# Will this change to a Trainium2 kernel pass its check?

The kernel runs 3 model parts in a row (nomic, lumina, bloom560) on the 8 cores of one Trainium2 chip. It is written with Tile and Bass and kept as a source tree under src/, which a build step joins into one file. The check builds it, runs it in the instruction-level simulator with the race detector on, and compares the outputs with a reference. The source before the change passes.

## The change

~~~diff
--- a/src/common/glu.py
+++ b/src/common/glu.py
@@ -24,10 +24,12 @@
     banks[1].give(mark)
     s.give(mark)
     return mark
-def first_tiles(core, banks, tiles, parts, silu):
+def first_tiles(core, banks, tiles, parts, silu, between=lambda: None):
     pe, at = core.nc.tensor, [0] * len(tiles)
     slots = [[banks.next(), banks.next()] for _ in tiles]
     for n, (marks, rhs, width, which) in enumerate(parts):
+        if n == 1:
+            between()
         early = marks if len(marks) == len(rhs) else ()
         for m in marks[len(early):]:
             m.wait(pe)
--- a/src/lumina/ffn.py
+++ b/src/lumina/ffn.py
@@ -5,6 +5,7 @@
 from src.common.sems import Ring, Slot
 from src.common.topology import NEAR
 from src.lumina.config import BLOCK, EARLY, FT, KD, NEXT, PAIR
+from src.lumina.out_proj import OUT, TURNED
 class Units:
     def __init__(self, core):
         t = core.t
@@ -56,7 +57,7 @@
     t = core.t
     parts = [(marks, [t[name][:, k, :] for k in range(KD)], columns, tiles) for marks, name, columns, tiles in (
         (ready, "l_h2T_own", BLOCK, range(4)), ((came,), "l_h2T", BLOCK, range(4)), ((next_came,), "l_h2b", NEXT, range(2, 4)))]
-    first_tiles(core, core.banks.ring(4, 5, 6, 7, 0, 1, 2, 3), [_tile(core, units, m) for m in FIRST], parts, core.l_silu)
+    first_tiles(core, core.banks.ring(*TURNED, *OUT), [_tile(core, units, m) for m in FIRST], parts, core.l_silu)
     _spent(core, units, 2)
     _spent(core, units, 0)
 def hidden(core, units, tiles, between=lambda: None):
--- a/src/lumina/flow.py
+++ b/src/lumina/flow.py
@@ -51,7 +51,9 @@
     b_cache.values(core, core.now())
     att.guard(fork, [turned])
     gates = [partial(l_out.gate, core, k) for ks in l_att.ORDER for k in ks]
-    scaled = att.run(l_att.UNITS, valued, [[], gates[0:5], [], gates[5:10], gates[10:]], on_dve=(0, 2), late=(2, [turned]))
+    for f in gates[:3]:
+        f()
+    scaled = att.run(l_att.UNITS, valued, [[], gates[3:5], [], gates[5:9], gates[9:]], on_dve=(0, 2), late=(2, [turned]))
     arrived, attended = l_att.send(core, exchange, scaled), core.now()
     x2 = l_out.project(core, arrived)
     projected = core.pe.mark()
--- a/src/lumina/fold.py
+++ b/src/lumina/fold.py
@@ -5,9 +5,9 @@
 from src.lumina.config import KD, KX
 PARTS = ((slice(0, 2), PAIR, 0), (slice(0, 2), SINGLE, 256), (slice(2, 3), slice(0, 192), 384))
 class Fold:
-    FIRST = 4
-    def __init__(self, core, came):
-        self.core, self.came = core, came
+    FIRST = 5
+    def __init__(self, core):
+        self.core = core
         self.ring = Ring(Slot(core.t["l_fold"][:, i, :, :]) for i in range(2))
     def between(self, m):
         core = self.core
--- a/src/lumina/mod.py
+++ b/src/lumina/mod.py
@@ -2,19 +2,17 @@
 from src.lumina.config import KD, MODS
 def condition(core):
     return core.on_act(core.t["l_scond"][:, :], core.params.col("l_cond", 0, KD), "Silu", (core.params.ready,))
-def matvec(core, tiles, ready):
+def matvec(core, ps, ready):
     t, pe = core.t, core.nc.tensor
     core.stream.need(pe, "l_wmod")
     ready.wait(pe)
-    ps = core.banks.slot[6].take(pe)
-    for m in tiles:
+    for m in range(MODS):
         inst = accumulate(core, ps[:, m:m + 1], [(t["l_wmod"][:, k, 128 * m:128 * (m + 1)], t["l_scond"][:, k:k + 1]) for k in range(KD)])
     return core.pe.by(inst)
-def share(core, exchange, done):
+def share(core, exchange, ps, done):
     t, v = core.t, core.nc.vector
     done.wait(v)
-    mark = core.dve.by(v.tensor_add(t["l_modc"][:, :], core.banks.slot[6].view[:, 0:MODS], core.params.col("l_b_mod", 0, MODS)))
-    core.banks.slot[6].give(mark)
+    mark = core.dve.by(v.tensor_add(t["l_modc"][:, :], ps[:, 0:MODS], core.params.col("l_b_mod", 0, MODS)))
     def moves(r):
         return [(to, t["l_modT"][:, r, :], t["l_modc"][:, :]) for to in range(8)]
     return exchange.post("l_mod", moves, [mark])
--- a/src/nomic/ffn.py
+++ b/src/nomic/ffn.py
@@ -12,13 +12,14 @@
         dests.append((cols, lambda view, a=first, n=n: view.rearrange("p (i j) -> p i j", j=BLOCK)[:, :, a:a + n]))
     cols = slice(128 * m, 128 * (m + 1))
     return [*([t[name][:, k, cols] for k in range(KD)] for name in ("n_wg", "n_wu")), dests]
-def hidden(core, ready, came, between):
+def hidden(core, ready, came, waiting, between):
     t, pe = core.t, core.nc.tensor
     core.stream.need(pe, "n_wg", "n_wu")
     core.glu_banks = core.banks.ring(4, 5, 6, 7)
     silu = Ring(Slot(t["n_silu"][:, i, :]) for i in range(2))
     parts = [(marks, [t["n_x1T"][:, s, k, :] for k in range(KD)], BLOCK, range(FIRST)) for s, marks in enumerate((ready, (came,)))]
-    mark = first_tiles(core, core.banks.ring(4, 5, 6, 7, 0, 1, 2, 3), [_tile(core, m) for m in range(FIRST)], parts, silu)
+    spare = core.banks.slot[3].view[:, UNIT:]
+    mark = first_tiles(core, core.banks.ring(4, 5, 6, 7, 0, 1, 2, 3), [_tile(core, m) for m in range(FIRST)], parts, silu, lambda: waiting(spare))
     rhs = [t["n_x1T"][:, :, k, :] for k in range(KD)]
     for m in range(FIRST, FT):
         mark = tile(core, *_tile(core, m)[:2], rhs, UNIT, silu, _tile(core, m)[2])
--- a/src/nomic/flow.py
+++ b/src/nomic/flow.py
@@ -91,7 +91,7 @@
     small(core)
     l_in.modulation(core)
     att.guard(fork, [])
-    arrived = n_att.send(core, exchange, att.run(n_att.UNITS, [valued], on_dve=range(5)))
+    arrived = n_att.send(core, exchange, att.run(n_att.UNITS, [valued], on_dve=range(4)))
     core.stream.quiet(arrived[-1])
     l_in.projections(core)
     tiles = n_out.begin(core, arrived)
@@ -99,9 +99,7 @@
     core.params.ready.wait(act)
     scond = l_mod.condition(core)
     core.pin_table()
-    l_mod.matvec(core, range(5), scond)
     tiles = n_out.project(core, tiles, arrived)
-    product = l_mod.matvec(core, range(5, 9), scond)
     marks = n_out.normalize(core, tiles)
     came = n_out.send(core, exchange, marks)
     core.stream.quiet(came)
@@ -109,9 +107,10 @@
     l_in.tables(core)
     core.l_units = l_ffn.Units(core)
     core.l_units.fetch([("d", 0), ("d", 1), ("g", 1)], core.now())
-    mod_came = l_mod.share(core, exchange, product)
     x1 = n_out.natural(core)
-    fold = l_fold.Fold(core, mod_came)
+    fold = l_fold.Fold(core)
+    def modulate(columns):
+        fold.came = l_mod.share(core, exchange, columns, l_mod.matvec(core, columns, scond))
     def between(m):
         fold.between(m)
         if m == 8:
@@ -122,7 +121,7 @@
             l_prep.turn(core, core.banks.ring(0, 1), core.l_spread)
         if m == 11:
             core.l_bounded = l_bound.decide(core, core.banks.slot[2], core.l_bounded)
-    hid = n_ffn.hidden(core, marks, came, between)
+    hid = n_ffn.hidden(core, marks, came, modulate, between)
     b_cache.load_keys(core, [core.pe.mark()])
     fed = core.pe.mark()
     main_came = n_ffn.sibling(core, exchange, hid)
~~~

## Review

The diff moves the modulation matvec of src/lumina/mod.py from bank slot 6 to a spare view of bank slot 3 inside the first feed-forward tiles. This look reads src/common/glu.py: in which order do first_tiles take, fill and give the banks, and where does the new between hook fall?

~~~text
$ cat -n src/common/glu.py | sed -n '1,75p'
1	from src.common.mm import accumulate
2	def tile(core, gate, up, rhs, width, silu, dests, between=lambda: None):
3	    pe = core.nc.tensor
4	    banks, done = [core.glu_banks.next(), core.glu_banks.next()], []
5	    for bank, weights in zip(banks, (gate, up)):
6	        ps = bank.take(pe)[:, 0:width]
7	        shaped = ps if len(rhs[0].shape) == 2 else ps.rearrange("p (a b) -> p a b", b=rhs[0].shape[-1])
8	        pairs = list(zip(weights, rhs))
9	        half = len(pairs) // 2
10	        accumulate(core, shaped, pairs[:half], stop=False)
11	        between()
12	        done.append(core.pe.by(accumulate(core, shaped, pairs[half:], start=False)))
13	        between()
14	    return _activate(core, banks, done, width, silu, dests)
15	def _activate(core, banks, done, width, silu, dests):
16	    v, s = core.nc.vector, silu.next()
17	    s.take(core.nc.scalar)
18	    act = core.on_act(s.view[:, 0:width], banks[0].view[:, 0:width], "Silu", (done[0],))
19	    banks[0].give(act)
20	    done[1].wait(v)
21	    act.wait(v)
22	    for out, pick in dests:
23	        mark = core.dve.by(v.tensor_mul(out, pick(s.view[:, 0:width]), pick(banks[1].view[:, 0:width])))
24	    banks[1].give(mark)
25	    s.give(mark)
26	    return mark
27	def first_tiles(core, banks, tiles, parts, silu):
28	    pe, at = core.nc.tensor, [0] * len(tiles)
29	    slots = [[banks.next(), banks.next()] for _ in tiles]
30	    for n, (marks, rhs, width, which) in enumerate(parts):
31	        early = marks if len(marks) == len(rhs) else ()
32	        for m in marks[len(early):]:
33	            m.wait(pe)
34	        for i in which:
35	            done = []
36	            for lhsT, bank in zip(tiles[i], slots[i]):
37	                ps = (bank.view if at[i] else bank.take(pe))[:, at[i]:at[i] + width]
38	                for k, operands in enumerate(zip(lhsT, rhs)):
39	                    if early:
40	                        early[k].wait(pe)
41	                    inst = accumulate(core, ps, [operands], start=k == 0, stop=k == len(rhs) - 1)
42	                done.append(core.pe.by(inst))
43	            at[i] += width
44	            if not any(i in later for *_, later in parts[n + 1:]):
45	                mark = _activate(core, slots[i], done, at[i], silu, tiles[i][2])
46	    return mark
47	def two_halves(core, bank, rows, lhsT, weights, out, gate=None):
48	    pe, v = core.nc.tensor, core.nc.vector
49	    ps = bank.take(pe)
50	    halves = [(ps[32 * j:32 * j + rows, :], weights(slice(512 * j, 512 * (j + 1)))) for j in range(2)]
51	    for k, a in enumerate(lhsT):
52	        for half, w in halves:
53	            accumulate(core, half, [(a, w[k])], start=k == 0, stop=k == len(lhsT) - 1)
54	    core.pe.by(core.last_matmul).wait(v)
55	    for j, (half, _) in enumerate(halves):
56	        cols = slice(512 * j, 512 * (j + 1))
57	        if gate is None:
58	            mark = core.dve.by(v.tensor_copy(out[:, cols], half))
59	        else:
60	            mark = core.dve.by(v.tensor_mul(out[:, cols], half, gate[32 * j:32 * j + rows, cols]))
61	    bank.give(mark)
62	    return mark
63	def copy_out(core, on_act, out, ps, done):
64	    if on_act:
65	        return core.on_act(out, ps, "Copy", (done,))
66	    done.wait(core.nc.vector)
67	    return core.dve.by(core.nc.vector.tensor_copy(out, ps))
~~~

Lines 27 to 46 answer it: part 0 takes the banks, the hook would run before part 1, and slots return at lines 19 and 24 inside _activate. This look reads src/nomic/ffn.py: what runs after first_tiles?

~~~text
$ cat -n src/nomic/ffn.py | sed -n '1,60p'
1	from src.common.glu import copy_out, first_tiles, tile
2	from src.common.mm import accumulate
3	from src.common.sems import Ring, Slot
4	from src.nomic.config import BLOCK, D, FT, KD, MAIN, REST, UNIT
5	HALF = D // 2
6	FIRST = 4
7	OWN, SIB, RESTS = slice(0, MAIN), slice(MAIN, 2 * MAIN), slice(2 * MAIN, UNIT)
8	def _tile(core, m):
9	    t, dests = core.t, []
10	    for first, n, at in ((0, MAIN, 0), (MAIN, REST, 2 * MAIN)):
11	        cols = t["n_hidT"][:, m, at:at + 2 * n].rearrange("p (i j) -> p i j", j=n)
12	        dests.append((cols, lambda view, a=first, n=n: view.rearrange("p (i j) -> p i j", j=BLOCK)[:, :, a:a + n]))
13	    cols = slice(128 * m, 128 * (m + 1))
14	    return [*([t[name][:, k, cols] for k in range(KD)] for name in ("n_wg", "n_wu")), dests]
15	def hidden(core, ready, came, between):
16	    t, pe = core.t, core.nc.tensor
17	    core.stream.need(pe, "n_wg", "n_wu")
18	    core.glu_banks = core.banks.ring(4, 5, 6, 7)
19	    silu = Ring(Slot(t["n_silu"][:, i, :]) for i in range(2))
20	    parts = [(marks, [t["n_x1T"][:, s, k, :] for k in range(KD)], BLOCK, range(FIRST)) for s, marks in enumerate((ready, (came,)))]
21	    mark = first_tiles(core, core.banks.ring(4, 5, 6, 7, 0, 1, 2, 3), [_tile(core, m) for m in range(FIRST)], parts, silu)
22	    rhs = [t["n_x1T"][:, :, k, :] for k in range(KD)]
23	    for m in range(FIRST, FT):
24	        mark = tile(core, *_tile(core, m)[:2], rhs, UNIT, silu, _tile(core, m)[2])
25	        between(m)
26	    return mark
27	def _down(core, which, rows, first, close, halves=range(2)):
28	    t, pe, out = core.t, core.nc.tensor, []
29	    for j in halves:
30	        cols = slice(HALF * j, HALF * (j + 1))
31	        ps = core.banks.slot[first + j].take(pe)[0:rows, 0:HALF]
32	        accumulate(core, ps, [(t["n_hidT"][:, k, which], t["n_wd"][:, k, cols]) for k in range(FT)], stop=close)
33	        out.append((ps, core.pe.by(core.last_matmul)))
34	    return out
35	def sibling(core, exchange, ready):
36	    t, marks, core.n_rests = core.t, [], []
37	    core.stream.need(core.nc.tensor, "n_wd")
38	    ready.wait(core.nc.tensor)
39	    for j, (ps, done) in enumerate(_down(core, SIB, MAIN, 0, True)):
40	        marks.append(copy_out(core, j, t["n_part_main"][:, HALF * j:HALF * (j + 1)], ps, done))
41	        core.banks.slot[j].give(marks[-1])
42	    return exchange.post("n_rs_main", lambda r: [(r ^ 1, t["n_rs_main"][:, :], t["n_part_main"][:, :])], marks)
43	def rests(core, j):
44	    [(ps, done)] = _down(core, RESTS, 2 * REST, 0, True, [j])
45	    core.n_rests.append((ps, done))
46	    return copy_out(core, j, core.t["n_part_rest"][REST:2 * REST, HALF * j:HALF * (j + 1)], ps[REST:2 * REST, :], done)
47	def share_rests(core, exchange, marks):
48	    t = core.t
49	    return exchange.post("n_rs_rest", lambda r: [(r ^ 1, t["n_rs_rest"][:, :], t["n_part_rest"][REST:2 * REST, :])], marks)
50	def own(core, name, came):
51	    t, pe, rows = core.t, core.nc.tensor, MAIN if name == "main" else REST
52	    halves = _down(core, OWN, MAIN, 2, False) if name == "main" else core.n_rests
53	    came.wait(pe)
54	    for j, (ps, _) in enumerate(halves):
55	        cols, ident = slice(HALF * j, HALF * (j + 1)), core.c["ident"][0:rows, 0:rows]
56	        pairs = [(ident, t[f"n_x1_{name}"][0:rows, cols]), (ident, t[f"n_rs_{name}"][0:rows, cols])]
57	        accumulate(core, ps[0:rows, :], pairs, start=False, skip_group_check=name == "rest")
58	    return [ps[0:rows, :] for ps, _ in halves], core.pe.by(core.last_matmul)
~~~

This look reads src/lumina/fold.py: where does Fold use came and FIRST?

~~~text
$ cat -n src/lumina/fold.py | sed -n '1,60p'
1	from src.common.heads import PAIR, SINGLE
2	from src.common.mm import accumulate
3	from src.common.sems import Ring, Slot
4	from src.lumina import mod
5	from src.lumina.config import KD, KX
6	PARTS = ((slice(0, 2), PAIR, 0), (slice(0, 2), SINGLE, 256), (slice(2, 3), slice(0, 192), 384))
7	class Fold:
8	    FIRST = 4
9	    def __init__(self, core, came):
10	        self.core, self.came = core, came
11	        self.ring = Ring(Slot(core.t["l_fold"][:, i, :, :]) for i in range(2))
12	    def between(self, m):
13	        core = self.core
14	        if m == self.FIRST:
15	            core.mod_ready = mod.vectors(core, self.came)
16	            for eng in (core.nc.scalar, core.nc.vector):
17	                core.stream.need(eng, "l_wraw")
18	        if 0 < m - self.FIRST <= KX:
19	            self._weights(m - self.FIRST - 1)
20	    def _weights(self, k):
21	        core, t, v = self.core, self.core.t, self.core.nc.vector
22	        raw, plus = t["l_wraw"], t["l_plus"]
23	        tmp = self.ring.next()
24	        tmp.take(core.nc.scalar)
25	        mark = core.on_act(tmp.view, raw[:, :, KX + k, :], "Copy", (core.mod_ready,), scale=plus[:, 0, KX + k:KX + k + 1])
26	        mark.wait(v)
27	        for n, heads, at in PARTS:
28	            low, high = raw[:, n, k, heads], tmp.view[:, n, heads]
29	            out = t["l_wf"][:, k, at:at + (heads.stop - heads.start) * (n.stop - n.start)].rearrange("p (n c) -> p n c", n=n.stop - n.start)
30	            mark = core.dve.by(v.scalar_tensor_tensor(out, low, plus[:, 0, k:k + 1], high, core.alu.mult, core.alu.add))
31	        tmp.give(mark)
32	def biases(core):
33	    t, pe = core.t, core.nc.tensor
34	    raw, mod0 = t["l_wraw"], t["l_modb"]
35	    core.stream.need(pe, "l_wraw")
36	    core.mod_ready.wait(pe)
37	    ps = core.banks.slot[6].take(pe)
38	    for n in range(2):
39	        for rows, col, heads in ((slice(0, 128), n, PAIR), (slice(64 * n, 64 * (n + 1)), 2, SINGLE)):
40	            accumulate(core, ps[rows, col:col + 1], [(raw[:, n, k, heads], mod0[:, k:k + 1]) for k in range(KD)])
41	    accumulate(core, ps[0:1, 64:256], [(mod0[:, k:k + 1], raw[:, 2, k, :]) for k in range(KD)])
42	    core.biased = core.pe.by(core.last_matmul)
43	def keep_biases(core):
44	    t, v, ps = core.t, core.nc.vector, core.banks.slot[6].view
45	    core.biased.wait(v)
46	    gains = [core.params.col(f"l_gain{m}") for m in range(3)]
47	    mark = core.dve.by(v.tensor_copy(t["l_bias"][:, 0, :], ps[:, 0:3]))
48	    core.dve.by(v.tensor_copy(t["l_vbias"][:, :], ps[0:1, 64:256]))
49	    mark.wait(v)
50	    for m in range(3):
51	        last = core.dve.by(v.tensor_mul(t["l_bias"][:, 1, m:m + 1], t["l_bias"][:, 0, m:m + 1], gains[m]))
52	    core.banks.slot[6].give(last)
53	    last.wait(core.nc.scalar)
54	def gate_row(core, n):
55	    t, pe, q = core.t, core.nc.tensor, n % 3
56	    j, out = ((2, t["l_m2"]), (5, t["l_m5"]))[n // 3]
57	    bank = core.banks.slot[(5, 7)[n % 2]]
58	    ps = bank.take(pe)
59	    for i in range(4):
60	        col = KD * j + 4 * q + i
~~~

The diff and these files show two hazards: l_wmod, l_scond or l_modc bytes reused before the later matvec; bank 3 shared by two accumulations. This look asks which sizes src/nomic/config.py sets.

~~~text
$ cat -n src/nomic/config.py | sed -n '1,60p'
1	T, D, FF, E = 1280, 768, 3072, 64
2	KD = D // 128
3	HEADS = 3
4	MAIN, REST = 128, 32
5	BLOCK = MAIN + REST
6	OWN = 4 * BLOCK
7	UNIT = 2 * BLOCK
8	FT = FF // 2 // 128
9	EPS = 1e-05
10	def block_of(rank):
11	    return 4 * (rank % 2) + rank // 2
12	AB, ABH = ("core_a", "core_b"), ("core_a", "core_b", "hbm")
13	SHARDS = {
14	    "nomic_w_q": (None, AB), "nomic_w_k": (None, AB), "nomic_w_v": (None, AB),
15	    "nomic_w_gate": (None, "hbm"), "nomic_w_up": (None, "hbm"), "nomic_w_down": ("hbm", None),
16	}
~~~

The diff shows that l_wmod, l_scond, l_modc and l_modT are now used later, so their bytes may have been handed on. This look asks which lines of src/ name these tiles, their placement included.

~~~text
$ grep -rnE 'l_wmod|l_scond|l_modc|l_modT|l_mod"|l_b_mod|l_cond' src
src/lumina/inputs.py:6:    p.vector("l_cond", ins["lumina_cond"][0])
src/lumina/inputs.py:7:    p.vector("l_b_mod", ins["lumina_b_mod"])
src/lumina/inputs.py:17:        core.stream.load("l_wmod", core.t["l_wmod"][:, k:k + 4, :], view[:, k:k + 4, :])
src/lumina/plan.py:18:    Region(core, P_MOD, P_TABLES, (N_PREP, N_OUT)).take("l_wmod", [128, KD, MODS * 128], BF16)
src/lumina/plan.py:49:    s.take("l_scond", [128, KD], BF16)
src/lumina/plan.py:50:    s.take("l_modc", [128, MODS], F32)
src/lumina/plan.py:51:    s.take("l_modT", [128, 8, MODS], F32)
src/lumina/mod.py:4:    return core.on_act(core.t["l_scond"][:, :], core.params.col("l_cond", 0, KD), "Silu", (core.params.ready,))
src/lumina/mod.py:7:    core.stream.need(pe, "l_wmod")
src/lumina/mod.py:11:        inst = accumulate(core, ps[:, m:m + 1], [(t["l_wmod"][:, k, 128 * m:128 * (m + 1)], t["l_scond"][:, k:k + 1]) for k in range(KD)])
src/lumina/mod.py:16:    mark = core.dve.by(v.tensor_add(t["l_modc"][:, :], core.banks.slot[6].view[:, 0:MODS], core.params.col("l_b_mod", 0, MODS)))
src/lumina/mod.py:19:        return [(to, t["l_modT"][:, r, :], t["l_modc"][:, :]) for to in range(8)]
src/lumina/mod.py:20:    return exchange.post("l_mod", moves, [mark])
src/lumina/mod.py:24:    flat = t["l_modT"][:, :, :].rearrange("p r m -> p (r m)")
src/lumina/out_proj.py:39:    mo, flat = t["l_mo"][1], t["l_modT"][:, :, :].rearrange("p r m -> p (r m)")
~~~

The grep shows l_wmod at src/lumina/plan.py line 18 in a Region between P_MOD and P_TABLES for (N_PREP, N_OUT), while the matvec moves into the feed-forward stage. This look reads src/lumina/plan.py: which tile takes those bytes next?

~~~text
$ cat -n src/lumina/plan.py | sed -n '1,77p'
1	from src.common.arena import Region
2	from src.common.core import BF16, F32
3	from src.common.layout import END, F1, F2, FFN_STATE, KEYS, P, P_FOLDED, P_MOD, P_TABLES, P_WORK, S, W, WO
4	from src.common.norms import Moments
5	from src.common.stages import L_ATT, L_FFN, L_FIN, L_OUT, L_QKV, N_ATT, N_FFN, N_FIN, N_OUT, N_PREP, N_QKV
6	from src.lumina import bound
7	from src.lumina.config import BLOCK, D, EARLY, FT, HEADS, KD, KX, MODS, NEXT, PAIR, T
8	def place(core, low):
9	    w = Region(core, W, W + 9 * 6144, None)
10	    for i, first in enumerate((N_FFN, N_FFN, N_FIN, N_FIN, N_FIN, N_FIN, N_FFN, L_QKV, L_QKV)):
11	        w.take(f"l_kept{i}" if i < 2 else f"l_unit{i - 2}", [128, 3072], BF16, (first, L_FFN))
12	    w = Region(core, FFN_STATE + 18432, F2, (L_FFN, L_FFN))
13	    for i in range(7, 10):
14	        w.take(f"l_unit{i}", [128, 3072], BF16)
15	    Region(core, WO, F2, (L_QKV, L_OUT)).take("l_wo", [128, KD, D], BF16)
16	    Region(core, P, P_FOLDED, (N_PREP, N_FFN)).take("l_wraw", [128, 3, KD, 64 * HEADS], BF16)
17	    Region(core, P_FOLDED, P_MOD, (N_FFN, L_QKV)).take("l_wf", [128, KX, 3 * 64 * HEADS], BF16)
18	    Region(core, P_MOD, P_TABLES, (N_PREP, N_OUT)).take("l_wmod", [128, KD, MODS * 128], BF16)
19	    low.take("l_cs", [128, 2, T // 128, 32], BF16)
20	    e = Region(core, P_TABLES, S, (N_PREP, N_ATT))
21	    e.take("l_nat", [128, T // 128, 256], BF16, (N_PREP, N_FFN))
22	    Region(core, P_TABLES, S, (N_FIN, L_ATT)).take("l_m2", [128, D], BF16)
23	    e.life = (N_QKV, L_QKV)
24	    e.take("l_tabT", [128, 2, T], BF16)
25	    low.take("l_m5", [128, D], BF16)
26	    Region(core, P_WORK, S, (N_FFN, N_FFN)).take("l_fold", [128, 2, 3, 64 * HEADS], F32)
27	    Region(core, P_WORK, S, (N_FIN, N_FIN)).take("l_xn", [128, D // 2], BF16)
28	    Region(core, P_MOD, P_WORK, (N_FIN, L_QKV)).take("l_xnT", [128, 8, KX, BLOCK], BF16)
29	    core.t["l_rope_at"] = Region(core, P_WORK, P_TABLES, (L_QKV, L_QKV))
30	    at = W + 9 * 6144, F1 + 6144, P_WORK, P_WORK + 3072, P_WORK + 9216
31	    *core.t["l_probs_at"], core.t["l_sums_at"] = [Region(core, a, a + 2048, (L_ATT, L_ATT)) for a in at]
32	    o = Region(core, P_WORK, P_WORK + 10400, (L_OUT, L_OUT))
33	    o.take("l_xn2", [128, D], BF16)
34	    o.at += 3072
35	    Region(core, o.at, S, (L_FIN, L_FIN)).take("l_gated_y", [128, 512], F32)
36	    o.take("l_h2T_own", [128, KD, BLOCK], BF16, (L_OUT, L_FFN))
37	    e = Region(core, P + 16384, P_WORK, (L_OUT, L_FIN))
38	    e.take("l_h2b", [128, KD, NEXT], BF16)
39	    e.take("l_x2b", [128, 8, NEXT], F32)
40	    e.take("l_bparts", [128, 1024], BF16)
41	    e.take("b_oparts", [128, 1024], BF16)
42	    e.take("l_x2b_own", [128, 8, NEXT], F32)
43	    e.take("l_h2b_own", [128, KD, NEXT], BF16)
44	    e.life = (L_FFN, L_FIN)
45	    e.take("l_hidb", [128, EARLY, NEXT], BF16)
46	    e.take("l_silu", [128, 2, PAIR + NEXT], BF16)
47	    core.t["spare"] = e
48	    s = Region(core, S, END, (N_PREP, L_FIN))
49	    s.take("l_scond", [128, KD], BF16)
50	    s.take("l_modc", [128, MODS], F32)
51	    s.take("l_modT", [128, 8, MODS], F32)
52	    s.take("l_plus", [128, 2, KD], F32)
53	    s.take("l_modb", [128, 8 * MODS], BF16)
54	    s.take("l_bias", [128, 2, 3], F32)
55	    s.take("l_vbias", [1, 64 * HEADS], BF16)
56	    s.take("l_ones", [1, 128], BF16)
57	    core.t["l_mo"] = [Moments(s, f"l_mo{i}", 4) for i in range(2)]
58	    core.t["small"] = s
59	    bound.place(core, s)
60	    a = Region(core, F2, P, (L_QKV, L_ATT))
61	    a.take("l_KT", [128, HEADS, T], BF16)
62	    a.take("l_QT", [128, HEADS, T], BF16)
63	    a.take("l_V", [128, T // 128, HEADS, 128], BF16)
64	    a.life = (L_ATT, L_OUT)
65	    a.take("l_mixA", [128, T], BF16)
66	    a.take("l_mixB", [64, T], BF16)
67	    Region(core, F1 + 3072, WO, (L_QKV, L_OUT)).take("l_mixT", [128, KD, BLOCK], BF16)
68	    b = Region(core, F2, P, (L_OUT, L_FIN))
69	    b.take("l_x2", [128, D], F32)
70	    b.life = (L_OUT, L_FFN)
71	    b.take("l_h2T", [128, KD, BLOCK], BF16)
72	    b.take("l_H", [128, KD, PAIR + NEXT], BF16)
73	    g = Region(core, FFN_STATE, FFN_STATE + 18432, (L_FFN, L_FIN))
74	    g.take("l_rs", [128, D], BF16)
75	    g.take("l_y", [128, D], BF16)
76	    g.take("l_hidT", [128, FT, PAIR], BF16)
77	    g.take("l_part", [128, D], BF16)
~~~

These lines place l_fold at P_WORK for N_FFN, perhaps above l_wmod, while fold.py line 25 waits for mod_ready before writing. This look asks which lines of src/ use P_MOD, P_WORK, P_TABLES or P_FOLDED.

~~~text
$ grep -rnE 'P_MOD|P_WORK|P_TABLES|P_FOLDED|^(S|P|END|LOW|MODS|KX|KD|N_[A-Z]+)[ ,=]' src
src/bloom/config.py:2:KD = D // 128
src/bloom/plan.py:3:from src.common.layout import F1, F2, KEYS, P, P_WORK, S, WO
src/bloom/plan.py:10:    Region(core, P_WORK, P_WORK + 6144, (L_FFN, END)).take("b_wqkv", [128, 3, KD, 128], BF16)
src/bloom/plan.py:11:    a = Region(core, P_WORK + 9216, S, (L_FFN, END))
src/common/layout.py:1:LOW, W, A, F1, WO, F2, P, S, END = 16512, 26624, 70400, 101248, 109568, 146432, 169728, 226304, 229368
src/common/layout.py:2:P_FOLDED = P + 13824
src/common/layout.py:3:P_MOD = P_FOLDED + 6912
src/common/layout.py:4:P_WORK = P_MOD + 12288
src/common/layout.py:5:P_TABLES = P_MOD + 27648
src/nomic/config.py:2:KD = D // 128
src/nomic/plan.py:3:from src.common.layout import A, F1, F2, P, P_FOLDED, P_MOD, W, WO
src/nomic/plan.py:12:    Region(core, P_FOLDED, P_MOD, (N_PREP, N_QKV)).take("n_wB", [128, KD, 128], BF16)
src/lumina/config.py:2:KD, KX = D // 128, D // 256
src/lumina/config.py:9:MODS = 9
src/lumina/plan.py:3:from src.common.layout import END, F1, F2, FFN_STATE, KEYS, P, P_FOLDED, P_MOD, P_TABLES, P_WORK, S, W, WO
src/lumina/plan.py:16:    Region(core, P, P_FOLDED, (N_PREP, N_FFN)).take("l_wraw", [128, 3, KD, 64 * HEADS], BF16)
src/lumina/plan.py:17:    Region(core, P_FOLDED, P_MOD, (N_FFN, L_QKV)).take("l_wf", [128, KX, 3 * 64 * HEADS], BF16)
src/lumina/plan.py:18:    Region(core, P_MOD, P_TABLES, (N_PREP, N_OUT)).take("l_wmod", [128, KD, MODS * 128], BF16)
src/lumina/plan.py:20:    e = Region(core, P_TABLES, S, (N_PREP, N_ATT))
src/lumina/plan.py:22:    Region(core, P_TABLES, S, (N_FIN, L_ATT)).take("l_m2", [128, D], BF16)
src/lumina/plan.py:26:    Region(core, P_WORK, S, (N_FFN, N_FFN)).take("l_fold", [128, 2, 3, 64 * HEADS], F32)
src/lumina/plan.py:27:    Region(core, P_WORK, S, (N_FIN, N_FIN)).take("l_xn", [128, D // 2], BF16)
src/lumina/plan.py:28:    Region(core, P_MOD, P_WORK, (N_FIN, L_QKV)).take("l_xnT", [128, 8, KX, BLOCK], BF16)
src/lumina/plan.py:29:    core.t["l_rope_at"] = Region(core, P_WORK, P_TABLES, (L_QKV, L_QKV))
src/lumina/plan.py:30:    at = W + 9 * 6144, F1 + 6144, P_WORK, P_WORK + 3072, P_WORK + 9216
src/lumina/plan.py:32:    o = Region(core, P_WORK, P_WORK + 10400, (L_OUT, L_OUT))
src/lumina/plan.py:37:    e = Region(core, P + 16384, P_WORK, (L_OUT, L_FIN))
~~~

The placements show l_modc and l_modT in region S with the life (N_PREP, L_FIN). This look reads src/lumina/mod.py to its end: what does vectors wait for, and on which engine?

~~~text
$ cat -n src/lumina/mod.py | sed -n '1,27p'
1	from src.common.mm import accumulate
2	from src.lumina.config import KD, MODS
3	def condition(core):
4	    return core.on_act(core.t["l_scond"][:, :], core.params.col("l_cond", 0, KD), "Silu", (core.params.ready,))
5	def matvec(core, tiles, ready):
6	    t, pe = core.t, core.nc.tensor
7	    core.stream.need(pe, "l_wmod")
8	    ready.wait(pe)
9	    ps = core.banks.slot[6].take(pe)
10	    for m in tiles:
11	        inst = accumulate(core, ps[:, m:m + 1], [(t["l_wmod"][:, k, 128 * m:128 * (m + 1)], t["l_scond"][:, k:k + 1]) for k in range(KD)])
12	    return core.pe.by(inst)
13	def share(core, exchange, done):
14	    t, v = core.t, core.nc.vector
15	    done.wait(v)
16	    mark = core.dve.by(v.tensor_add(t["l_modc"][:, :], core.banks.slot[6].view[:, 0:MODS], core.params.col("l_b_mod", 0, MODS)))
17	    core.banks.slot[6].give(mark)
18	    def moves(r):
19	        return [(to, t["l_modT"][:, r, :], t["l_modc"][:, :]) for to in range(8)]
20	    return exchange.post("l_mod", moves, [mark])
21	def vectors(core, came):
22	    t, v = core.t, core.nc.vector
23	    came.wait(v)
24	    flat = t["l_modT"][:, :, :].rearrange("p r m -> p (r m)")
25	    for i, j in enumerate((1, 4)):
26	        core.dve.by(v.tensor_scalar_add(t["l_plus"][:, i, :], flat[:, KD * j:KD * (j + 1)], 1.0))
27	    return core.dve.by(v.tensor_copy(t["l_modb"][:, :], flat))
~~~

P_WORK is P_MOD + 12288 and P_TABLES is P_MOD + 27648, so l_fold overlaps l_wmod, ordered by mod_ready after the exchange. The lines so far use Slot.take, give and Mark.wait without showing them. This look reads src/common/sems.py: which waits does take put on an engine?

~~~text
$ cat -n src/common/sems.py | sed -n '1,38p'
1	class Mark:
2	    def __init__(self, count, n):
3	        self.count, self.n = count, n
4	    def wait(self, eng):
5	        self.count.wait(eng, self.n)
6	class Count:
7	    every = []
8	    def __init__(self, tc, name):
9	        self.name, self.sem, self.n, self.passed = name, tc.alloc_semaphore(name), 0, {}
10	        Count.every.append(self)
11	    def by(self, inst, step=1):
12	        inst.then_inc(self.sem, step)
13	        self.n += step
14	        return Mark(self, self.n)
15	    def mark(self):
16	        return Mark(self, self.n)
17	    def wait(self, eng, n):
18	        key = str(eng.engine)
19	        if n > self.passed.get(key, 0):
20	            eng.wait_ge(self.sem, n)
21	            self.passed[key] = n
22	class Slot:
23	    def __init__(self, view):
24	        self.view, self.owed = view, []
25	    def take(self, *engs):
26	        for mark in self.owed:
27	            for eng in engs:
28	                mark.wait(eng)
29	        return self.view
30	    def give(self, *marks):
31	        self.owed = list(marks)
32	class Ring:
33	    def __init__(self, slots):
34	        self.slots, self.turn = list(slots), 0
35	    def next(self):
36	        slot = self.slots[self.turn % len(self.slots)]
37	        self.turn += 1
38	        return slot
~~~

After hidden, src/nomic/flow.py loads keys after a PE mark, while the last fold moves to m equal 11. This look asks where KEYS lies, what load_keys fills, and which line allocates the banks.

~~~text
$ grep -rnE 'KEYS|FFN_STATE =|def load_keys|def turn\(|b_KT|b_kraw|b_keys|start=start|last_matmul =|class Banks|def wide|def unwide|alloc_psum|b_K' src
src/bloom/plan.py:3:from src.common.layout import F1, F2, KEYS, P, P_WORK, S, WO
src/bloom/plan.py:7:    Region(core, KEYS, F1, (L_QKV, B_ATT)).take("b_KT", [128, B, PAST], BF16)
src/bloom/plan.py:9:    Region(core, WO, WO + 18432, (N_FIN, N_FIN)).take("b_K", [128, B, 2, 256], BF16)
src/bloom/attention.py:47:            accumulate(core, ps[32 * c:32 * (c + 1), :], [(t["b_Q"][:, 4 * c + i, :], t["b_KT"][:, 4 * c + i, :])], start=i == 0, stop=i == 3)
src/bloom/cache.py:7:def load_keys(core, after):
src/bloom/cache.py:10:            core.stream.load("b_K", core.t["b_K"][:, first:first + 8, h, :], _keys(core.ins["bloom560_k_past"], first, 8, h), after)
src/bloom/cache.py:11:def turn(core, banks, two):
src/bloom/cache.py:13:    core.stream.need(pe, "b_K")
src/bloom/cache.py:16:    moves = [(ps[64 * h:64 * (h + 1), 512 * b + 128 * j:512 * b + 128 * (j + 1)], t["b_K"][:, 2 * two + b, h, 64 * j:64 * (j + 1)])
src/bloom/cache.py:19:    out = t["b_KT"][:, 2 * two:2 * two + 2, :].rearrange("p b c -> p (b c)")
src/common/mm.py:4:        inst = core.nc.tensor.matmul(out, lhsT=lhsT, rhs=rhs, start=start and i == 0, stop=stop and i == last, **kw)
src/common/mm.py:5:    core.last_matmul = inst
src/common/params.py:26:    def turn(self, bank):
src/common/banks.py:5:class Banks:
src/common/banks.py:7:        self.all = nc.alloc_psum_tensor("psum_all", [128, 8 * BANK], F32)
src/common/banks.py:11:    def wide(self, *firsts):
src/common/banks.py:17:    def unwide(self, ring):
src/common/layout.py:6:FFN_STATE = WO
src/common/layout.py:7:KEYS = F1 - 16384
src/nomic/bound.py:7:KEYS = 64
src/nomic/bound.py:12:        self.at = {"q": 0, "k": KEYS}
src/nomic/bound.py:21:        if self.at == {"q": 0, "k": KEYS}:
src/nomic/bound.py:38:        for i, (kind, first) in enumerate((("q", 0), ("k", KEYS))):
src/lumina/handover.py:11:def turn(core, banks, ready):
src/lumina/plan.py:3:from src.common.layout import END, F1, F2, FFN_STATE, KEYS, P, P_FOLDED, P_MOD, P_TABLES, P_WORK, S, W, WO
src/lumina/prep.py:12:def turn(core, ring, ready):
~~~

Still undecided is bank 3, where the Vector engine reads columns while later matmuls write others. This look asks what docs/ say on one bank shared by groups and engines.

~~~text
$ grep -rnE '[Ss]ame (PSUM )?bank|zero region|zero_region|accumulation group|pending.?zero|bank collision|[Rr]ace detector.*(bank|byte|PSUM)|group_check' docs
(library or docs, not printed)
~~~

The docs grep pointed to docs/trainium-docs/memories/02-psum.md line 206: the race detector reports unordered accesses by two engines to one bank and quadrant, whatever their bytes. Tile may serialise such pairs, but here explicit marks order the engines. Open question for the run: does the Vector read in bank 3 collide with the PE writes of part 1?

## Verdict

1. The change moves the modulation matvec from bank 6 to bank 3, columns 320 onward, between parts 0 and 1 of first_tiles.
2. Before, share read bank 6, and give made later takers wait for tensor_add.
3. Now matvec is ordered before tensor_add by done.wait(v), but glu.py line 37 uses bank.view without take in part 1. PE then waits for the n_x1T arrival, not for tensor_add, and writes columns 160:320 of bank 3 while the Vector engine may read 320:329.
4. The bytes differ, the bank does not; the detector counts by bank and quadrant (02-psum.md line 206). This weighs most and likely fires. Whether Tile serialises this pair was not read; likely not.
5. l_wmod outlives its N_OUT label: l_fold at P_WORK overlaps it, but fold.py line 25 waits for mod_ready, behind tensor_add on the Vector engine: closed.
6. Fold.FIRST 5 still gives six folds, m 6 to 11; FT is 3072/2/128 = 12: closed.

Forecast: data race.

## The check

~~~text
tile_stack_nomic_lumina_bloom560.py: 54 modules, 2461 lines
E   concourse.bass_interp.WorkerRaceCondition: Worker process crashed during simulation: 1 (exit code 1)
E   Worker 1 raised bass_rust.PsumBankConflict: PSUM bank conflict (core 0): PE WRITE(psum_all) and the earlier DVE READ(psum_all) both use PSUM bank 3, partitions 0-31, and nothing orders them: the earlier instruction is DVE instruction #96 and engine PE is only synchronized with DVE instructions through #91. Two engines may not access one 2048-byte PSUM bank within the same 32-partition quadrant at the same time, reads included and whether or not their bytes overlap (here partitions 0-127 on DVE and 0-127 on PE): the bank is one single-ported RAM per partition and the hardware does not arbitrate. On trn2 the NEFF runs to completion and NRT reports TRAINIUM_NC_ERROR_TYPE_PSUM_COLLISION (NRT_EXEC_COMPLETED_WITH_ERR, code 1004), a colliding read can return corrupted data and a colliding Activation or DVE write is mostly dropped; measured for every pairing of a PE write, an Activation read or write and a DVE read or write in one block, clean across quadrants and across banks. Order the two with a semaphore wait, or put them on different banks. (neuron-cc's scheduler fences such pairs, 
E   Prior Instruction I-1597 : DVE TensorTensor wait:S[pe]>=132 out=[dt.float32@timed_kernel/l_modc_173_set:[[9, 128], [1, 9]]] in=[dt.float32@psum_all_set+1856:[[4096, 128], [1, 9]], dt.float32@timed_kernel/param_cols_288_set+24:[[128, 128], [1, 9]]] op=AluOpType.add  update:S[dve]++1 layer=timed_kernel
E   Current Instruction I-1660 :  PE Matmult out=[dt.float32@psum_all_set+1696:[[4096, 128], [1, 160]]] in=[dt.bfloat16@timed_kernel/n_x1T_115_set+960:[[1920, 128], [1, 160]], dt.bfloat16@timed_kernel/n_wu_100_set+384:[[9216, 128], [1, 128]]] start_tensor_calc=True stop_tensor_calc=False tile_size=(128, 128) tile_position=(0, 0)  layer=timed_kernel
E   Prior READ AP: PhysicalAccessPattern(ap=[[4096, 128], [1, 9]], offset=1856, dtype=dt.float32, dynamic_ap_info=None, memref='psum_all', memsetref='psum_all_set', shape_register=None, bass_ap=None)
E   Current WRITE AP: PhysicalAccessPattern(ap=[[4096, 128], [1, 160]], offset=1696, dtype=dt.float32, dynamic_ap_info=None, memref='psum_all', memsetref='psum_all_set', shape_register=None, bass_ap=None)
E   Prior Instruction Traceback:
E     File "test_sim_stack_nomic_lumina_bloom560.py", line 1161, in test_tile_stack_nomic_lumina_bloom560
E       _rtest()
E     File "test_sim_stack_nomic_lumina_bloom560.py", line 867, in test_tile_stack_nomic_lumina_bloom560
E       _ret = tile_stack_nomic_lumina_bloom560_kernel(tc, ins, outs)
E     File "src/main.py:8, in tile_stack_nomic_lumina_bloom560_kernel
E       schedule__run(tc, ins, outs)
E     File "src/schedule.py:44, in schedule__run
E       lumina_flow__layer(core, exchange, *nomic_flow__layer(core, exchange))
E     File "src/nomic/flow.py:124, in nomic_flow__layer
E       hid = nomic_ffn__hidden(core, marks, came, modulate, between)
E     File "src/nomic/ffn.py:22, in nomic_ffn__hidden
E       mark = common_glu__first_tiles(core, core.banks.ring(4, 5, 6, 7, 0, 1, 2, 3), [nomic_ffn___tile(core, m) for m in range(nomic_ffn__FIRST)], parts, silu, lambda: waiting(spare))
E     File "src/common/glu.py:32, in common_glu__first_tiles
E       between()
E     File "src/nomic/ffn.py:22, in <lambda>
E       mark = common_glu__first_tiles(core, core.banks.ring(4, 5, 6, 7, 0, 1, 2, 3), [nomic_ffn___tile(core, m) for m in range(nomic_ffn__FIRST)], parts, silu, lambda: waiting(spare))
E     File "src/nomic/flow.py:113, in modulate
E       fold.came = lumina_mod__share(core, exchange, columns, lumina_mod__matvec(core, columns, scond))
E     File "src/lumina/mod.py:15, in lumina_mod__share
E       mark = core.dve.by(v.tensor_add(t["l_modc"][:, :], ps[:, 0:lumina_config__MODS], core.params.col("l_b_mod", 0, lumina_config__MODS)))
E   Current Instruction Traceback:
E     File "test_sim_stack_nomic_lumina_bloom560.py", line 1161, in test_tile_stack_nomic_lumina_bloom560
E       _rtest()
E     File "test_sim_stack_nomic_lumina_bloom560.py", line 867, in test_tile_stack_nomic_lumina_bloom560
E       _ret = tile_stack_nomic_lumina_bloom560_kernel(tc, ins, outs)
E     File "src/main.py:8, in tile_stack_nomic_lumina_bloom560_kernel
E       schedule__run(tc, ins, outs)
E     File "src/schedule.py:44, in schedule__run
E       lumina_flow__layer(core, exchange, *nomic_flow__layer(core, exchange))
E     File "src/nomic/flow.py:124, in nomic_flow__layer
E       hid = nomic_ffn__hidden(core, marks, came, modulate, between)
E     File "src/nomic/ffn.py:22, in nomic_ffn__hidden
E       mark = common_glu__first_tiles(core, core.banks.ring(4, 5, 6, 7, 0, 1, 2, 3), [nomic_ffn___tile(core, m) for m in range(nomic_ffn__FIRST)], parts, silu, lambda: waiting(spare))
E     File "src/common/glu.py:43, in common_glu__first_tiles
E       inst = common_mm__accumulate(core, ps, [operands], start=k == 0, stop=k == len(rhs) - 1)
E     File "src/common/mm.py:4, in common_mm__accumulate
E       inst = core.nc.tensor.matmul(out, lhsT=lhsT, rhs=rhs, start=start and i == 0, stop=stop and i == last, **kw)
1 failed
~~~

## Finding the cause

The run answers the open question: PsumBankConflict names bank 3, the tensor_add of src/lumina/mod.py line 15 as the earlier Vector read, and a matmul of first_tiles as the later PE write. src/common/exchange.py line 71 keeps the tensor_add mark in own of the returned mark. Does a PE wait on that mark before part 1 cure the conflict?

The message names bank 3: the Vector tensor_add of src/lumina/mod.py line 15 reads offset 1856, which is 3 * 512 + 320, and the PE matmul of src/common/glu.py line 43 writes offset 1696, which is 3 * 512 + 160, for 160 columns. The change places the modulation product in the spare columns of bank slot 3 (spare in src/nomic/ffn.py) and calls share from the hook before part 1. Part 1 then uses bank.view without take, and its wait for n_x1T does not cover tensor_add. PE is synchronized with Vector instructions through #91, while the read is #96. The removed give of bank 6 had ordered later takers behind that read; moving the product into a bank still being filled, with no such mark, set it off.

~~~diff
--- a/src/nomic/flow.py
+++ b/src/nomic/flow.py
@@ -111,6 +111,8 @@
     fold = l_fold.Fold(core)
     def modulate(columns):
         fold.came = l_mod.share(core, exchange, columns, l_mod.matvec(core, columns, scond))
+        for m in fold.came.own:
+            m.wait(pe)
     def between(m):
         fold.between(m)
         if m == 8:
~~~

PE waits for the tensor_add mark before part 1 begins, so its matmuls into bank 3 follow the Vector read and the conflict should disappear. No Vector work ahead of tensor_add seen in the read lines needs part 1, so no deadlock is expected. The check likely passes.

~~~text
tile_stack_nomic_lumina_bloom560.py: 54 modules, 2463 lines
Relative error of output 0 in the simulator: 4.432e-03
Relative error of output 1 in the simulator: 5.051e-03
Relative error of output 2 in the simulator: 6.641e-03
1 passed
~~~

## Why

The change moves the modulation product from bank 6 to columns 320 onward of bank 3, inside first_tiles of src/common/glu.py. There share's tensor_add in src/lumina/mod.py reads 9 columns on the Vector engine, and part 1 writes columns 160 to 319 of that bank through bank.view, without take. The n_x1T wait before part 1 did not order the write after the read: the run raised PsumBankConflict, with PE synchronized through Vector instruction #91 and the read at #96. Adding just a PE wait for tensor_add's mark in modulate of src/nomic/flow.py made the check pass; whether a later wait, before the last tile's part 1, suffices was not run. In these runs, disjoint columns of one bank failed with the PE write unordered after the Vector read, and held once PE waited for that read's mark.

Read before the verdict: src/common/glu.py:1-75, src/nomic/ffn.py:1-60, src/lumina/fold.py:1-60, src/nomic/config.py:1-60, src/lumina/plan.py:1-77, src/lumina/mod.py:1-27, src/common/sems.py:1-38.
